# Will this change to a Trainium2 kernel pass its check?

The kernel runs 3 model parts in a row (unet, mamba780, pythia1b) on the 8 cores of one Trainium2 chip. It is written with Tile and Bass and kept as a source tree under src/, which a build step joins into one file. The check builds it, runs it in the instruction-level simulator with the race detector on, and compares the outputs with a reference. The source before the change passes.

## The change

~~~diff
--- a/src/common/kit.py
+++ b/src/common/kit.py
@@ -9,6 +9,6 @@
         self.sections = Sections(tc)
         self.stream = Stream(tc)
         nc = tc.nc
-        self.pid, self.apid, self.ppid = nc.sync.partition_id(), nc.scalar.partition_id(), nc.gpsimd.partition_id()
+        self.pid, self.apid, self.vpid = nc.sync.partition_id(), nc.scalar.partition_id(), nc.vector.partition_id()
         self.arena.pack("const", 0, *consts.PLACES)
 
--- a/src/common/order.py
+++ b/src/common/order.py
@@ -25,6 +25,7 @@
         for c in counts:
             c.n, c.tensors, c.early = 0, [], {}
         self.pe, self.act, self.dve, self.pool, self.aux = counts
+        self.rows = []
     def all_own(self, *tensors):
         for c in (self.pe, self.act, self.dve, self.pool, self.aux):
             if c.n:
--- a/src/common/warm.py
+++ b/src/common/warm.py
@@ -1,8 +1,10 @@
 def warm(k, name, count, bank=7):
+    with k.sections.open(name) as s:
+        busy(k, s, count, bank)
+def busy(k, s, count, bank=7):
     a, T = k.arena, k.nc.tensor
-    with k.sections.open(name) as s:
-        for _ in range(count):
-            ins = T.matmul(a.bank[bank][:, :], lhsT=a["ident"][:, :], rhs=a["blank"][:, :], start=True, stop=True)
-        s.pe.up(ins)
-        s.pe.owns(a["ident"], a["blank"], a.bank[bank])
+    for _ in range(count):
+        ins = T.matmul(a.bank[bank][:, :], lhsT=a["ident"][:, :], rhs=a["blank"][:, :], start=True, stop=True)
+    s.pe.up(ins)
+    s.pe.owns(a["ident"], a["blank"], a.bank[bank])
 
--- a/src/mamba/layer.py
+++ b/src/mamba/layer.py
@@ -14,17 +14,17 @@
     words = mybir.dt.int32
     gather(k.tc, (a["ma.pays"][:, :, :].bitcast(words), a["ma.pay"][:, :].bitcast(words), "R p n -> S p R n", None))
     prep.wrap(k)
-    rows.partial(k, 0, 4)
-    tail.finish(k)
+    tail.finish(k, lambda s: rows.partial(k, s, 0, 5))
+def rest(k, s, part):
+    rows.partial(k, s, *((5, 8), (8, 12))[part])
 def reduce(k):
     a = k.arena
-    rows.partial(k, 4, 9)
-    reduce_columns(k.tc, *((a[f"ma.sum{i}"][:, :], a[f"ma.part{i}"][:, :], "R p (S c) -> S p c") for i in range(3)), stream=ROWS)
+    part, total = a["ma.part"][:, :, :, :].rearrange("p s i c -> p (s i c)"), a["ma.sum"][:, :, :].rearrange("p i c -> p (i c)")
+    reduce_columns(k.tc, (total, part, "R p (S x) -> S p x"), stream=ROWS)
 def rows_out(k):
     a = k.arena
-    rows.finish(k, k.ppid)
-    gather(k.tc, *((a[f"ma.y1.{i}"][:, :], a[f"ma.y1s{i}"][:, :], "R p c -> S p (R c)", None) for i in range(3)), stream=ROWS)
+    rows.finish(k, k.vpid)
+    gather(k.tc, (a["ma.y1"][:, :, :], a["ma.y1s"][:, :, :], "R p i c -> S p i (R c)", None), stream=ROWS)
 def store(k, outs):
-    for i in range(3):
-        k.nc.sync.dma_start(out=outs[1][128 * i : 128 * i + 128, :], in_=k.arena[f"ma.y1.{i}"][:, :])
+    k.nc.sync.dma_start(out=outs[1][:, :].rearrange("(i p) c -> p i c", p=128), in_=k.arena["ma.y1"][:, :, :])
 
--- a/src/mamba/plan.py
+++ b/src/mamba/plan.py
@@ -22,6 +22,6 @@
         ("ma.res", [128, 12, 24], BF16), ("ma.mid", [128, 12, 24], F32), ("ma.tot", [128, 27], F32), ("ma.pay", [128, 342], BF16), ("ma.pays", [128, 8, 342], BF16), ("xp", [128, 16, 24], BF16),
     )
     a.pack("u", 32768, ("ma.acc", [128, VAL + 2, POS], F32))
-    a.pack("u", 32768, *((f"ma.part{i}", [128, 1536], BF16) for i in range(3)), *((f"ma.{n}{i}", [128, 192], BF16) for n in ("sum", "y1s") for i in range(3)))
-    a.pack("u", 32768 + 7680 + 5120 + 3904, *((f"ma.y1.{i}", [128, 1536], BF16) for i in range(3)))
+    a.pack("u", 32768, ("ma.part", [128, 8, 3, 192], BF16), ("ma.sum", [128, 3, 192], BF16), ("ma.y1s", [128, 3, 192], BF16))
+    a.pack("u", 32768 + 7680 + 5120 + 3904, ("ma.y1", [128, 3, 1536], BF16))
 
--- a/src/mamba/rows.py
+++ b/src/mamba/rows.py
@@ -2,37 +2,33 @@
 from concourse import mybir
 from src.mamba.config import GROUP, VAL
 ALU = mybir.AluOpType
-BANKS = (0, 1, 2, 5)
+BANKS = (1, 2, 5, 6)
 RING = len(BANKS)
-def partial(k, first, last):
+def partial(k, s, first, last):
     nc, a = k.nc, k.arena
-    T, V, A, yg, wo = nc.tensor, nc.vector, nc.scalar, a["ma.yg"], a["ma.wo"]
-    with k.sections.open(f"ma.rows{first}") as s:
-        freed = []
-        for at in range(last - first):
-            i, n = divmod(first + at, 3)
-            bank, part = a.bank[BANKS[at % RING]], a[f"ma.part{i}"]
-            if at >= RING:
-                line, count = freed[at - RING]
-                line.hold(T, count)
-            for m in range(VAL):
-                ins = T.matmul(bank[:, :], lhsT=yg[:, m, 128 * i : 128 * i + 128], rhs=wo[:, m, 512 * n : 512 * n + 512], start=m == 0, stop=m == VAL - 1)
-            e, line = (V, s.dve) if at % 2 else (A, s.act)
-            s.pe.hold(e, s.pe.up(ins))
-            freed.append((line, line.up((V.tensor_copy if at % 2 else A.copy)(out=part[:, 512 * n : 512 * n + 512], in_=bank[:, :]))))
-            line.owns(part, bank)
-            s.pe.owns(bank)
-        s.pe.owns(yg, wo)
+    T, A, yg, wo, part = nc.tensor, nc.scalar, a["ma.yg"], a["ma.wo"], a["ma.part"]
+    freed = s.rows
+    for n in range(first, last):
+        at, (i, n) = len(freed), divmod(n, 4)
+        bank = a.bank[BANKS[at % RING]]
+        if at >= RING:
+            s.act.hold(T, freed[at - RING])
+        for m in range(VAL):
+            ins = T.matmul(bank[:, 0:384], lhsT=yg[:, m, 128 * i : 128 * i + 128], rhs=wo[:, m, 384 * n : 384 * n + 384], start=m == 0, stop=m == VAL - 1)
+        s.pe.hold(A, s.pe.up(ins))
+        freed.append(s.act.up(A.copy(out=part[:, 2 * n : 2 * n + 2, i, :], in_=bank[:, 0:384].rearrange("p (s c) -> p s c", c=GROUP))))
+        s.act.owns(bank)
+        s.pe.owns(bank)
+    s.pe.owns(yg, wo)
+    s.act.owns(part)
 def finish(k, pid):
     nc, a = k.nc, k.arena
-    P, tot = nc.gpsimd, a["ma.tot"]
+    V, tot, total, y1s = nc.vector, a["ma.tot"], a["ma.sum"], a["ma.y1s"]
     with k.sections.open("ma.y1") as s:
         for i in range(3):
-            total, y1s, y0 = a[f"ma.sum{i}"], a[f"ma.y1s{i}"], a[f"y0.{i}"]
-            s.pool.up(P.tensor_scalar(out=total[:, :], in0=total[:, :], scalar1=tot[:, 24 + i : 25 + i], scalar2=None, op0=ALU.mult))
-            s.pool.chain(P)
-            s.pool.up(P.tensor_tensor(out=y1s[:, :], in0=total[:, :], in1=y0[:, bass.ds(pid * GROUP, GROUP)], op=ALU.add))
-            s.pool.done(y1s)
-            s.pool.owns(total, y0)
-        s.pool.owns(tot)
+            y0 = a[f"y0.{i}"]
+            s.dve.up(V.scalar_tensor_tensor(
+                out=y1s[:, i, :], in0=total[:, i, :], scalar=tot[:, 24 + i : 25 + i], in1=y0[:, bass.ds(pid * GROUP, GROUP)], op0=ALU.mult, op1=ALU.add))
+            s.dve.owns(y0)
+        s.dve.owns(tot, total, y1s)
 
--- a/src/mamba/tail.py
+++ b/src/mamba/tail.py
@@ -28,11 +28,12 @@
         s.pe.owns(y2, yg, wo, ones)
         s.dve.owns(pay)
         s.all_own(bank)
-def finish(k):
+def finish(k, fill):
     nc, a = k.nc, k.arena
     T, V, pays, tot, xp, res = nc.tensor, nc.vector, a["ma.pays"], a["ma.tot"], a["xp"], a["ma.res"]
     bank = a.bank[SUM]
     with k.sections.open("ma.finish") as s:
+        fill(s)
         preload(k, LOGS)
         for r in range(8):
             ins = T.matmul(bank[:, 0:N], lhsT=a["ident"][:, :], rhs=pays[:, r, 0:N], start=r == 0, stop=r == 7)
--- a/src/pythia/layer.py
+++ b/src/pythia/layer.py
@@ -1,7 +1,7 @@
 from src.common.exchange import gather
 from src.pythia import attend, finish, mlp, norm, qkv
-def enter(k):
-    norm.run(k)
+def enter(k, fill):
+    norm.run(k, fill)
 def project(k):
     qkv.run(k)
 def attention(k):
--- a/src/pythia/norm.py
+++ b/src/pythia/norm.py
@@ -5,7 +5,7 @@
 from src.pythia.plan import at
 ALU = mybir.AluOpType
 SUMS = 0
-def run(k):
+def run(k, fill):
     nc, a = k.nc, k.arena
     T, A, V, P, xp, ones, col = nc.tensor, nc.scalar, nc.vector, nc.gpsimd, a["xp"], a["ones"], a["py.col"]
     x2, mean, var, c, cm, ha, hm, xb = (a["py." + n] for n in ("x2", "mean", "var", "c", "cm", "ha", "hm", "xb"))
@@ -18,6 +18,7 @@
         for t in range(IN):
             ins = T.matmul(bank[:, 0:B], lhsT=ones[:, :], rhs=xp[:, t, :], start=t == 0, stop=t == IN - 1)
         s.pe.hold(V, s.pe.up(ins))
+        fill(s, 0)
         up(V.tensor_scalar_mul(mean[:, :], bank[:, 0:B], 1.0 / CH))
         s.dve.chain(V)
         up(V.tensor_tensor(out=c[:, :, :], in0=xp[:, :, :], in1=each(mean), op=ALU.subtract))
@@ -28,7 +29,9 @@
             ins = T.matmul(bank[:, B : 2 * B], lhsT=ones[:, :], rhs=x2[:, t % 12, :], start=t == 0, stop=t == IN - 1)
         s.pe.hold(A, s.pe.up(ins))
         rsqrt_act(k, s, var[:, :], bank[:, B : 2 * B], 1.0 / CH)
-        s.act.hold(V)
+        scaled = s.act.n
+        fill(s, 1)
+        s.act.hold(V, scaled)
         up(V.tensor_tensor(out=c[:, :, :], in0=c[:, :, :], in1=each(var), op=ALU.mult))
         s.dve.hold(P)
         s.pool.up(P.tensor_tensor(out=cm[:, :, :], in0=c[:, :, :], in1=over("g_m"), op=ALU.mult))
--- a/src/schedule.py
+++ b/src/schedule.py
@@ -38,28 +38,28 @@
     unet_load.queries(k, ins)
     consts.scan(k)
     unet_setup.spread(k, 7)
-    warm(k, "warm1", 10)
+    warm(k, "warm1", 14)
     unet.conv1(k)
     gate(a["un.H1b1"])
     unet_load.values(k, ins)
     unet_load.output(k, ins)
     mamba_load.steps(k, ins)
     unet_setup.columns(k)
-    mamba_setup.vectors(k, 7)
-    warm(k, "warm2", 10)
+    mamba_setup.vectors(k, 6)
+    warm(k, "warm2", 6)
     unet.conv2(k)
-    pythia_setup.vectors(k, 7)
-    warm(k, "warm3", 10)
+    pythia_setup.vectors(k, 6)
+    warm(k, "warm3", 8)
     gate(a["un.H0b1"])
     mamba_load.inputs(k, ins)
     pythia_load.keys(k, ins)
     mamba_load.outputs(k, ins)
     pythia_load.cache(k, ins)
     unet.attention(k)
-    warm(k, "warm4", 8)
+    warm(k, "warm4", 12)
     unet.finish(k)
     pythia_setup.turn_keys(k, 0, 6)
-    warm(k, "warm5", 8)
+    warm(k, "warm5", 24)
     gate(a["y0.3"])
     pythia_load.attention(k, ins)
     pythia_load.up(k, ins)
@@ -68,7 +68,7 @@
     mamba.body(k)
     pythia_load.down(k, ins)
     mamba.share(k)
-    pythia.enter(k)
+    pythia.enter(k, lambda s, part: mamba.rest(k, s, part))
     mamba.reduce(k)
     pythia.project(k)
     pythia.attention(k)
--- a/src/unet/conv.py
+++ b/src/unet/conv.py
@@ -1,5 +1,6 @@
 from concourse import mybir
 from src.common.tables import SILU, preload
+from src.common.warm import busy
 from src.unet import norm
 from src.unet.config import ROW, TAPS
 ALU = mybir.AluOpType
@@ -23,15 +24,17 @@
             for odd in (0, 1):
                 for j in range(TAPS):
                     for t in range(ROW // 2):
+                        first = residual is None and odd == j == t == 0
                         last = odd == 1 and j == TAPS - 1 and t == ROW // 2 - 1
-                        first = residual is None and odd == j == t == 0
                         ins = T.matmul(acc, lhsT=H[i // 2][odd][:, t, 128 * (i % 2) + j : 128 * (i % 2) + j + 128], rhs=w[:, j, 2 * t + odd, :], start=first, stop=last)
+                if odd == 0 and i:
+                    turn(i - 1)
             made.append(s.pe.up(ins))
             evacuate(i)
-            if i:
-                turn(i - 1)
         turn(3)
+        busy(k, s, 4)
         norm.apply(k, s, which, n, silu)
+        busy(k, s, 10)
         s.pe.owns(*H[0], *H[1], w, y, *([residual] if residual is not None else []))
         s.dve.owns(y, bias)
         for i in range(4):
~~~

## Review

How do the counters up, hold, chain, owns and done work in src/common/order.py, and where does the added rows list live?

~~~text
$ cat -n src/common/order.py | sed -n '1,45p'
1	from contextlib import contextmanager
2	SETS = 6
3	LINES = ("pe", "act", "dve", "pool", "aux")
4	def views(tensors):
5	    return [t[:] for t in {t.name: t for t in tensors}.values()]
6	class Count:
7	    def __init__(self, tc, name):
8	        self.sem, self.n, self.tensors, self.early = tc.alloc_semaphore(name), 0, [], {}
9	    def up(self, ins, by=1):
10	        ins.then_inc(self.sem, by)
11	        self.n += by
12	        return self.n
13	    def hold(self, engine, n=None):
14	        n = self.n if n is None else n
15	        if n > 0:
16	            engine.wait_ge(self.sem, n)
17	    def owns(self, *tensors):
18	        self.tensors += tensors
19	    def done(self, *tensors):
20	        self.early.setdefault(self.n, []).extend(tensors)
21	    def chain(self, engine):
22	        self.hold(engine)
23	class Section:
24	    def __init__(self, counts):
25	        for c in counts:
26	            c.n, c.tensors, c.early = 0, [], {}
27	        self.pe, self.act, self.dve, self.pool, self.aux = counts
28	    def all_own(self, *tensors):
29	        for c in (self.pe, self.act, self.dve, self.pool, self.aux):
30	            if c.n:
31	                c.owns(*tensors)
32	class Sections:
33	    def __init__(self, tc):
34	        self.tc, self.turn = tc, 0
35	        self.sets = [[Count(tc, f"{line}{i}") for line in LINES] for i in range(SETS)]
36	    @contextmanager
37	    def open(self, name):
38	        counts = self.sets[self.turn % SETS]
39	        self.turn += 1
40	        done, s = {}, Section(counts)
41	        with self.tc.tile_critical(name=name, done=done):
42	            yield s
43	            for c in counts:
44	                for n, tensors in sorted({**c.early, **({c.n: c.early.get(c.n, []) + c.tensors} if c.n else {})}.items()):
45	                    done[(c.sem, n)] = views(tensors)
~~~

The counters share one semaphore per line across a section, and rows starts empty in each Section. What do the other waits of ma.finish in src/mamba/tail.py depend on, and which banks does it use besides SUM?

~~~text
$ cat -n src/mamba/tail.py | sed -n '1,55p'
1	from concourse import mybir
2	from src.common.arena import F32
3	from src.common.norm import rsqrt_act
4	from src.common.tables import LOGS, preload
5	from src.mamba.config import INNER, POS, TAIL, VAL
6	ALU = mybir.AluOpType
7	PART, SUM = 3, 4
8	N = 12 * TAIL
9	SQ = TAIL + 3
10	def squares(pay):
11	    return pay.bitcast(F32)[..., N // 2 : N // 2 + SQ]
12	def partial(k):
13	    nc, a = k.nc, k.arena
14	    T, V, y2, yg, wo, ones, pay = nc.tensor, nc.vector, a["ma.y2"], a["ma.yg"], a["ma.wo"], a["ones"], a["ma.pay"]
15	    bank, last = a.bank[PART], slice(POS - TAIL, POS)
16	    with k.sections.open("ma.partial") as s:
17	        for m in range(VAL):
18	            T.matmul(bank[:, N : N + TAIL], lhsT=ones[:, :], rhs=y2[:, m, last], start=m == 0, stop=m == VAL - 1)
19	        for i in range(3):
20	            for m in range(VAL):
21	                T.matmul(bank[:, N + TAIL + i : N + TAIL + i + 1], lhsT=y2[:, m, 128 * i : 128 * i + 128], rhs=ones[:, 0:1], start=m == 0, stop=m == VAL - 1)
22	        for n in range(12):
23	            for m in range(VAL):
24	                ins = T.matmul(bank[:, TAIL * n : TAIL * n + TAIL], lhsT=wo[:, m, 128 * n : 128 * n + 128], rhs=yg[:, m, last], start=m == 0, stop=m == VAL - 1)
25	        s.pe.hold(V, s.pe.up(ins))
26	        s.dve.up(V.tensor_copy(out=pay[:, 0:N], in_=bank[:, 0:N]))
27	        s.dve.up(V.tensor_copy(out=squares(pay[:, :]), in_=bank[:, N : N + SQ]))
28	        s.pe.owns(y2, yg, wo, ones)
29	        s.dve.owns(pay)
30	        s.all_own(bank)
31	def finish(k):
32	    nc, a = k.nc, k.arena
33	    T, V, pays, tot, xp, res = nc.tensor, nc.vector, a["ma.pays"], a["ma.tot"], a["xp"], a["ma.res"]
34	    bank = a.bank[SUM]
35	    with k.sections.open("ma.finish") as s:
36	        preload(k, LOGS)
37	        for r in range(8):
38	            ins = T.matmul(bank[:, 0:N], lhsT=a["ident"][:, :], rhs=pays[:, r, 0:N], start=r == 0, stop=r == 7)
39	        s.pe.up(ins)
40	        s.dve.up(V.tensor_reduce(out=tot[:, :], in_=squares(pays[:, :, :]).rearrange("p r c -> p c r"), axis=mybir.AxisListType.X, op=ALU.add))
41	        s.dve.hold(nc.scalar)
42	        rsqrt_act(k, s, tot[:, :], tot[:, :], 1.0 / INNER)
43	        s.act.hold(V)
44	        s.pe.hold(V)
45	        sums = bank[:, 0:N].rearrange("p (n t) -> p n t", t=TAIL)
46	        scale = tot[:, 0:TAIL].unsqueeze(1).to_broadcast([128, 12, TAIL])
47	        mid = a["ma.mid"]
48	        s.dve.up(V.tensor_tensor(out=mid[:, :, :], in0=sums, in1=scale, op=ALU.mult))
49	        s.dve.chain(V)
50	        s.dve.up(V.tensor_tensor(out=xp[:, 0:12, :], in0=mid[:, :, :], in1=res[:, :, :], op=ALU.add))
51	        s.dve.chain(V)
52	        s.dve.up(V.tensor_copy(out=xp[:, 12:16, :], in_=xp[:, 0:4, :]))
53	        s.pe.owns(a["ident"])
54	        s.dve.owns(xp, mid, res)
55	        s.all_own(pays, tot, bank)
~~~

The change runs the rows fill inside the section of src/pythia/norm.py, which no printed line has shown whole. Which holds without a count, which banks and which tiles does that section use?

~~~text
$ cat -n src/pythia/norm.py | sed -n '1,53p'
1	from concourse import mybir
2	from src.common.norm import rsqrt_act
3	from src.common.tables import LOGS, preload
4	from src.pythia.config import B, CH, IN
5	from src.pythia.plan import at
6	ALU = mybir.AluOpType
7	SUMS = 0
8	def run(k):
9	    nc, a = k.nc, k.arena
10	    T, A, V, P, xp, ones, col = nc.tensor, nc.scalar, nc.vector, nc.gpsimd, a["xp"], a["ones"], a["py.col"]
11	    x2, mean, var, c, cm, ha, hm, xb = (a["py." + n] for n in ("x2", "mean", "var", "c", "cm", "ha", "hm", "xb"))
12	    bank = a.bank[SUMS]
13	    over = lambda n: col[:, at(n)[0] : at(n)[1]].unsqueeze(2).to_broadcast([128, IN, B])
14	    each = lambda t: t[:, :].unsqueeze(1).to_broadcast([128, IN, B])
15	    with k.sections.open("py.norm") as s:
16	        preload(k, LOGS)
17	        up = s.dve.up
18	        for t in range(IN):
19	            ins = T.matmul(bank[:, 0:B], lhsT=ones[:, :], rhs=xp[:, t, :], start=t == 0, stop=t == IN - 1)
20	        s.pe.hold(V, s.pe.up(ins))
21	        up(V.tensor_scalar_mul(mean[:, :], bank[:, 0:B], 1.0 / CH))
22	        s.dve.chain(V)
23	        up(V.tensor_tensor(out=c[:, :, :], in0=xp[:, :, :], in1=each(mean), op=ALU.subtract))
24	        s.dve.chain(V)
25	        up(V.tensor_tensor(out=x2[:, :, :], in0=c[:, 0:12, :], in1=c[:, 0:12, :], op=ALU.mult))
26	        s.dve.hold(T)
27	        for t in range(IN):
28	            ins = T.matmul(bank[:, B : 2 * B], lhsT=ones[:, :], rhs=x2[:, t % 12, :], start=t == 0, stop=t == IN - 1)
29	        s.pe.hold(A, s.pe.up(ins))
30	        rsqrt_act(k, s, var[:, :], bank[:, B : 2 * B], 1.0 / CH)
31	        s.act.hold(V)
32	        up(V.tensor_tensor(out=c[:, :, :], in0=c[:, :, :], in1=each(var), op=ALU.mult))
33	        s.dve.hold(P)
34	        s.pool.up(P.tensor_tensor(out=cm[:, :, :], in0=c[:, :, :], in1=over("g_m"), op=ALU.mult))
35	        s.pool.chain(P)
36	        s.pool.up(P.tensor_tensor(out=hm[:, :, :], in0=cm[:, :, :], in1=over("b_m"), op=ALU.add))
37	        s.dve.chain(V)
38	        up(V.tensor_tensor(out=xb[:, :, :], in0=c[:, :, :], in1=over("g_a"), op=ALU.mult))
39	        s.dve.chain(V)
40	        up(V.tensor_tensor(out=ha[:, :, :], in0=xb[:, :, :], in1=over("b_a"), op=ALU.add))
41	        s.pe.owns(xp, x2, ones, bank)
42	        s.act.owns(var, bank)
43	        s.pool.owns(col, c, cm, hm)
44	        s.dve.owns(xp, x2, mean, var, c, xb, ha, col, bank)
45	def residual(k):
46	    nc, a = k.nc, k.arena
47	    P, xb, col = nc.gpsimd, a["py.xb"], a["py.col"]
48	    over = lambda n: col[:, at(n)[0] : at(n)[1]].unsqueeze(2).to_broadcast([128, IN, B])
49	    with k.sections.open("py.residual") as s:
50	        s.pool.up(P.tensor_tensor(out=xb[:, :, :], in0=a["xp"][:, :, :], in1=over("b_o"), op=ALU.add))
51	        s.pool.chain(P)
52	        s.pool.up(P.tensor_tensor(out=xb[:, :, :], in0=xb[:, :, :], in1=over("b_down"), op=ALU.add))
53	        s.pool.owns(xb, a["xp"], col)
~~~

The change adds busy calls and moves turn in src/unet/conv.py. What do evacuate and turn wait for, and which banks are the accumulators in?

~~~text
$ cat -n src/unet/conv.py | sed -n '1,39p'
1	from concourse import mybir
2	from src.common.tables import SILU, preload
3	from src.unet import norm
4	from src.unet.config import ROW, TAPS
5	ALU = mybir.AluOpType
6	def run(k, name, H, w, bias, residual, y, which, n, silu):
7	    nc, a = k.nc, k.arena
8	    ident, T = a["ident"], nc.tensor
9	    with k.sections.open(name) as s:
10	        if silu:
11	            preload(k, SILU)
12	        made, copied = [], []
13	        def evacuate(i):
14	            s.pe.hold(nc.vector, made[i])
15	            copied.append(s.dve.up(nc.vector.tensor_tensor(out=y[:, i, :], in0=a.bank[i][:, 0:160], in1=bias[:, :], op=ALU.add)))
16	        def turn(i):
17	            s.dve.hold(T, copied[i])
18	            norm.turn(k, s, y, i)
19	        for i in range(4):
20	            acc = a.bank[i][:, 0:160]
21	            if residual is not None:
22	                T.matmul(acc, lhsT=ident[:, :], rhs=residual[:, i, :], start=True, stop=False)
23	            for odd in (0, 1):
24	                for j in range(TAPS):
25	                    for t in range(ROW // 2):
26	                        last = odd == 1 and j == TAPS - 1 and t == ROW // 2 - 1
27	                        first = residual is None and odd == j == t == 0
28	                        ins = T.matmul(acc, lhsT=H[i // 2][odd][:, t, 128 * (i % 2) + j : 128 * (i % 2) + j + 128], rhs=w[:, j, 2 * t + odd, :], start=first, stop=last)
29	            made.append(s.pe.up(ins))
30	            evacuate(i)
31	            if i:
32	                turn(i - 1)
33	        turn(3)
34	        norm.apply(k, s, which, n, silu)
35	        s.pe.owns(*H[0], *H[1], w, y, *([residual] if residual is not None else []))
36	        s.dve.owns(y, bias)
37	        for i in range(4):
38	            s.pe.owns(a.bank[i])
39	            s.dve.owns(a.bank[i])
~~~

The change's conv section calls norm.apply between two busy runs on bank 7. Which banks and waits does src/unet/norm.py use in turn and apply?

~~~text
$ cat -n src/unet/norm.py | sed -n '1,67p'
1	from concourse import mybir
2	from src.common.norm import rsqrt
3	from src.common.tables import SILU, preload
4	from src.unet.config import EPS, HALF, SIDE
5	ALU = mybir.AluOpType
6	ACT = mybir.ActivationFunctionType
7	TURN, MIX = (4, 5), 6
8	def turn(k, s, src, i):
9	    nc, st = k.nc, k.arena["un.st"]
10	    s.dve.hold(nc.tensor)
11	    for j in (0, 1):
12	        half = k.arena.half(TURN[j])
13	        ins = nc.tensor.transpose(out=half[0:HALF, 128 * i : 128 * i + 128], in_=src[:, i, j::2], identity=k.arena["ident"][:, :])
14	    s.pe.hold(nc.vector, s.pe.up(ins))
15	    for j in (0, 1):
16	        s.dve.up(nc.vector.bn_stats(out=st[:, 2 * i + j, :], in_=k.arena.half(TURN[j])[0:HALF, 128 * i : 128 * i + 128]))
17	def apply(k, s, which, n, silu):
18	    nc, a = k.nc, k.arena
19	    st, mv, gm, ga, var, A, B = (a["un." + n] for n in ("st", "mv", "gm", "ga", "var", "A", "B"))
20	    gain, bias = a[f"un.g{which}"], a[f"un.b{which}"]
21	    T = [a.half(b) for b in TURN]
22	    dve, V, P = s.dve, nc.vector, nc.gpsimd
23	    dve.chain(V)
24	    dve.up(V.bn_aggr(out=mv[:, :], in_=st[:, :, :].rearrange("p a b -> p (a b)")))
25	    dve.chain(V)
26	    mean = mv[:, 0:1]
27	    dve.up(V.scalar_tensor_tensor(out=mv[:, 1:2], in0=mean, scalar=mean, in1=mv[:, 1:2], op0=ALU.mult, op1=ALU.add))
28	    dve.hold(nc.tensor)
29	    mix = a.bank[MIX]
30	    s.pe.up(nc.tensor.matmul(mix[0:HALF, 0:2], lhsT=a["gmix"][:, :], rhs=mv[:, :], start=True, stop=True))
31	    s.pe.hold(V)
32	    dve.up(V.tensor_copy(out=gm[:, :], in_=mix[0:HALF, 0:2]))
33	    dve.chain(V)
34	    mean = gm[:, 0:1]
35	    dve.up(V.scalar_tensor_tensor(out=var[:, :], in0=mean, scalar=mean, in1=gm[:, 1:2], op0=ALU.mult, op1=ALU.subtract, reverse1=True))
36	    dve.hold(P)
37	    rsqrt(k, s, var[:, :], var[:, :], EPS)
38	    dve.up(V.tensor_scalar(out=ga[:, :], in0=gain[:, :], scalar1=mean, scalar2=None, op0=ALU.mult))
39	    dve.chain(V)
40	    s.pool.hold(V)
41	    dve.up(V.tensor_scalar(out=A[:, :], in0=gain[:, :], scalar1=var[:, 0:1], scalar2=None, op0=ALU.mult))
42	    dve.up(V.scalar_tensor_tensor(out=B[:, :], in0=ga[:, :], scalar=var[:, 0:1], in1=bias[:, :], op0=ALU.mult, op1=ALU.subtract, reverse1=True))
43	    ready = dve.n
44	    dve.hold(nc.scalar, ready)
45	    for b, h in enumerate("ab"):
46	        for j in (0, 1):
47	            hs, src = a[f"un.hs{n}{h}{j}"], T[j][0:HALF, 255 * b : 255 * b + 257]
48	            out = hs[:, 1 - b : SIDE - b]
49	            if silu or j == 0:
50	                func = ACT.Silu if silu else ACT.Identity
51	                s.act.up(nc.scalar.activation(out=out, in_=src, func=func, bias=B[:, j : j + 1], scale=A[:, j : j + 1]))
52	                s.act.done(hs)
53	            else:
54	                dve.hold(V, ready)
55	                dve.up(V.tensor_scalar(out=out, in0=src, scalar1=A[:, j : j + 1], scalar2=B[:, j : j + 1], op0=ALU.mult, op1=ALU.add))
56	                dve.done(hs)
57	    s.all_own(A, B, a.bank[TURN[0]], a.bank[TURN[1]])
58	    s.pool.owns(var)
59	    dve.owns(st, mv, gm, ga, var, gain, bias, a.bank[MIX])
60	    s.pe.owns(mv, a["gmix"], a["ident"], a.bank[MIX])
61	def first(k, x, n):
62	    with k.sections.open("un.norm1") as s:
63	        preload(k, SILU)
64	        for i in range(4):
65	            turn(k, s, x, i)
66	        apply(k, s, 1, n, True)
67	        s.pe.owns(x)
~~~

The change packs ma.part, ma.sum, ma.y1s and ma.y1 as whole tiles in zone u. Who else lies at those offsets in src/mamba/plan.py?

~~~text
$ cat -n src/mamba/plan.py | sed -n '1,26p'
1	from src.common.arena import BF16, F32
2	from src.mamba.config import IN, MINE, POS, VAL
3	ROWS = 35
4	G_A, G_O, TAP = 0, 12, 15
5	def tap(m, j):
6	    return TAP + 3 * j + m if m < VAL else TAP + 12 + 2 * j + m - VAL
7	def weights(a):
8	    a.pack("w1", 0, ("ma.wu", [128, IN, MINE + 256], BF16), ("ma.wz", [128, IN, MINE], BF16), ("ma.h", [128, IN, POS], BF16))
9	    a.pack("w2", 0, ("ma.wdt", [128, IN, 6], BF16), ("ma.wo", [128, VAL, 1536], BF16))
10	    a.pack(
11	        "vec", 2560,
12	        ("ma.rows", [ROWS, 128], BF16), ("ma.col", [128, ROWS], F32), ("ma.head", [1, 18], BF16), ("ma.per", [128, 12], F32), ("ma.skip", [128, 3], F32), ("ma.na", [128, 6], F32),
13	    )
14	def place(a):
15	    at = a.pack("u", 32768, ("ma.xs", [128, 3, 1280], BF16), ("ma.free", [128, 4512], BF16))
16	    at = a.pack("u", at, ("ma.uc", [128, VAL + 2, POS], BF16), ("ma.sg", [128, VAL, POS], BF16), ("ma.vd", [128, 3, MINE], BF16), ("ma.link", [128, 768], BF16))
17	    at = a.pack("u", at, ("ma.fade", [128, 6, 768], BF16), ("ma.y", [128, VAL, POS], BF16), ("ma.y2", [128, VAL, POS], BF16), ("ma.yg", [128, VAL, POS], BF16))
18	    a.pack(
19	        "u", at,
20	        ("ma.R3", [96, POS], BF16), ("ma.run", [6, POS], F32), ("ma.lo", [6, POS], BF16),
21	        ("ma.ss", [128, 3, 2], F32), ("ma.rs", [128, 3], F32), ("ma.dt", [128, 3, 6], F32), ("ma.dta", [128, 3, 6], F32), ("ma.d3", [128, 3, 18], BF16), ("ma.nrun", [128, 3, 6], F32),
22	        ("ma.res", [128, 12, 24], BF16), ("ma.mid", [128, 12, 24], F32), ("ma.tot", [128, 27], F32), ("ma.pay", [128, 342], BF16), ("ma.pays", [128, 8, 342], BF16), ("xp", [128, 16, 24], BF16),
23	    )
24	    a.pack("u", 32768, ("ma.acc", [128, VAL + 2, POS], F32))
25	    a.pack("u", 32768, *((f"ma.part{i}", [128, 1536], BF16) for i in range(3)), *((f"ma.{n}{i}", [128, 192], BF16) for n in ("sum", "y1s") for i in range(3)))
26	    a.pack("u", 32768 + 7680 + 5120 + 3904, *((f"ma.y1.{i}", [128, 1536], BF16) for i in range(3)))
~~~

Which pythia tiles lie in zone u in src/pythia/plan.py, and at which offsets?

~~~text
$ cat -n src/pythia/plan.py | sed -n '1,32p'
1	from src.common.arena import BF16, F32
2	from src.pythia.config import B, EARLY, HEAD, IN, PART, PAST, UP
3	VECTORS = (("g_a", IN), ("b_a", IN), ("g_m", IN), ("b_m", IN), ("b_o", IN), ("b_down", IN), ("b_up", UP), ("b_q", PART), ("b_k", PART), ("b_v", PART))
4	ROWS = sum(n for _, n in VECTORS)
5	def at(name):
6	    first = 0
7	    for n, rows in VECTORS:
8	        if n == name:
9	            return first, first + rows
10	        first += rows
11	def weights(a):
12	    a.pack("w3", 0, *((f"py.{n}", [128, IN, HEAD], BF16) for n in ("wq", "wk", "wv")), ("py.wo", [128, PART, 2048], BF16))
13	    a.pack("kv", 0, ("py.keys", [128, PART, B, PAST], BF16), ("py.v", [128, B, HEAD], BF16))
14	    a.pack("w3", 0, ("py.raw", [128, B, HEAD], BF16))
15	    a.pack("u", 0, ("py.wup", [128, IN, 1024], BF16))
16	    a.pack("w1", 0, ("py.wdown0", [128, EARLY, 2048], BF16), ("py.wdown1", [128, UP - EARLY, 2048], BF16))
17	    a.pack(
18	        "vec", 3200,
19	        ("py.rows", [ROWS, 128], BF16), ("py.col", [128, ROWS], F32), ("py.turn", [128, 2], BF16), ("py.bq", [128, PART], F32),
20	    )
21	def place(a):
22	    small = [128, PART, B]
23	    a.pack(
24	        "u", 59456,
25	        ("py.x2", [128, 12, B], BF16), ("py.mean", [128, B], F32), ("py.var", [128, B], F32), ("py.c", [128, IN, B], F32), ("py.cm", [128, IN, B], F32),
26	        ("py.ha", [128, IN, B], BF16), ("py.hm", [128, IN, B], BF16), ("py.q", small, BF16), ("py.k", small, BF16), ("py.vn", small, F32), ("py.kq", small, F32),
27	        ("py.sT", [128, B], F32), ("py.nm", [B, 1], F32), ("py.tot", [B, 1], F32), ("py.e", [B, PAST + 1], F32), ("py.p", [B, PAST + 1], BF16),
28	        ("py.pT", [128, B], BF16), ("py.dg", [B, B], BF16), ("py.t", small, F32), ("py.mix", small, BF16), ("py.pre", [128, UP, B], F32), ("py.hid", [128, UP, B], BF16),
29	        ("py.xb", [128, IN, B], F32), ("py.part", [128, IN, B], BF16), ("py.y", [128, IN, B], BF16),
30	    )
31	    a.pack("w2", 0, ("py.all", [128, 8, IN * B], BF16))
32	    a.pack("kv", 0, ("py.rowsout", [B, 2048], BF16))
~~~

In src/mamba/plan.py as changed, ma.part ends at 32768+9216=41984, before ma.y1 at 49472. py.norm now has act increments from rsqrt_act before the second fill. Which act, dve and pool counts do rsqrt and rsqrt_act in src/common/norm.py raise and wait for?

~~~text
$ cat -n src/common/norm.py | sed -n '1,17p'
1	from concourse import mybir
2	ALU = mybir.AluOpType
3	ACT = mybir.ActivationFunctionType
4	def rsqrt(k, s, out, src, eps, scale=1.0):
5	    P = k.nc.gpsimd
6	    n, w = out.shape[0], out.free_size()
7	    s.pool.up(P.tensor_scalar(out=out, in0=src, scalar1=scale, scalar2=eps, op0=ALU.mult, op1=ALU.add))
8	    s.pool.chain(P)
9	    power = k.arena["power"]
10	    s.pool.owns(power)
11	    return s.pool.up(P.tensor_tensor(out=out, in0=out, in1=power[0:n, 0:w], op=ALU.pow))
12	def rsqrt_act(k, s, out, src, scale):
13	    A, eps = k.nc.scalar, k.arena["eps5"]
14	    s.act.up(A.activation(out=out, in_=src, func=ACT.Ln, bias=eps[0 : out.shape[0], :], scale=scale))
15	    s.act.chain(A)
16	    s.act.owns(eps)
17	    return s.act.up(A.activation(out=out, in_=out, func=ACT.Exp, scale=-0.5))
~~~

rsqrt_act raises act twice, so scaled covers its Exp. Do gather and reduce_columns in src/common/exchange.py accept one operand, and what do they hand the pattern to?

~~~text
$ cat -n src/common/exchange.py | sed -n '1,14p'
1	from concourse.alu_op_type import AluOpType
2	GROUPS = [list(range(8))]
3	ARRIVALS = 16
4	def gather(tc, *parts, stream=None):
5	    with tc.collective(replica_groups=GROUPS, shared_outs=[p[0] for p in parts], sems=len(parts), stream=stream) as cc:
6	        counts = [cc.remote_dma_broadcast_einops(dst, src, remote_sem=sem, repeat=pattern, sizes=sizes) for sem, (dst, src, pattern, sizes) in zip(cc.sems, parts)]
7	        for sem, n, part in zip(cc.sems, counts, parts):
8	            assert n == ARRIVALS
9	            cc.wait_inc(sem, n, acquire=[part[0]])
10	def reduce_columns(tc, *parts, stream=None):
11	    with tc.collective(replica_groups=GROUPS, shared_outs=[p[0] for p in parts], shared_ins=[p[1] for p in parts], sems=len(parts), stream=stream) as cc:
12	        counts = [cc.remote_dma_broadcast_einops(dst, src, remote_sem=sem, reduce=pattern, op=AluOpType.add) for sem, (dst, src, pattern) in zip(cc.sems, parts)]
13	        for sem, n, (dst, src, _) in zip(cc.sems, counts, parts):
14	            cc.wait_inc(sem, n, acquire=[dst], acquire_for_writing=[src])
~~~

gather and reduce_columns hand the pattern to remote_dma_broadcast_einops, and gather asserts 16 arrivals. The merged patterns remain open. Which library lines show a reduce or repeat pattern with split and merged axes?

~~~text
$ grep -rnE '(repeat|reduce)=f?"[A-Za-z (){}]+->|-> ?S p|does not encode|bytes per (run|element|descriptor)|contiguous.*(destination|strict_dest)|strict_dest.*(contig|rais|refus)' lib/concourse
(library or docs, not printed)
~~~

mesh.py line 263 uses the same column form with middle axes for repeat, which matches the new gather, and a column split for reduce. Memory, banks and counts rest on the printed lines; layouts rest on a like form in mesh.py. Does the changed kernel pass the check?

## Verdict

1. The change moves the row products into ma.finish and py.norm, merges the row tiles and the broadcasts within each of their collectives, moves ma.y1 to DVE, and puts PE filler and earlier turns in conv.
2. Memory: ma.part ends at 32768+9216=41984, where part0 to part2 ended; ma.sum and ma.y1s end at 44288, below ma.y1 at 49472, which ends at 58688, below the Pythia tiles at 59456. Nothing new is shared.
3. Banks: the rows use 1, 2, 5, 6; ma.finish sums in 4 (tail.py line 7), py.norm in 0 (norm.py line 7). From the fifth product on, PE waits for the act count of the copy four earlier.
4. Counts: each counter is raised by one engine in these sections. V waits at scaled, taken after the Exp in rsqrt_act, and later copies cannot delay it. owns is keyed at final counts, so Tile orders the reduce after the copies.
5. conv: turn(i-1) transposes into banks 4 and 5 while bank i, 1 to 3, accumulates, so no group is broken; PE's wait in turn is for DVE work issued earlier, and DVE's evacuation holds for the count of the finished product, so no cycle arises. Bank 7 is listed by busy.
6. Columns: each block of 384 is two groups of 192, so S, i, c agree with the gather back.
7. Open: the encoding of the merged patterns (mesh.py has a like form) and the DVE register offset; both likely work, and weigh most.

Forecast: passes.

## The check

~~~text
tile_stack_unet_mamba780_pythia1b.py: 43 modules, 1612 lines
Relative error of output 0 in the simulator: 3.511e-03
Relative error of output 1 in the simulator: 5.359e-03
Relative error of output 2 in the simulator: 5.941e-03
1 passed
~~~

## What the pass rests on

The run passed with relative errors of 3.511e-03, 5.359e-03 and 5.941e-03, which does not show which order carries it. The ring wait in rows.partial is taken away here, with the banks and the copies left alone. Does the race detector report PE overwriting a bank whose ACT copy is not ordered before it?

In src/mamba/rows.py the act wait on PE keeps product at from overwriting the bank that the copy of product at - 4 still reads. Both fills go through four banks: ma.finish makes five products there and py.norm makes seven, so bank 1 is reused within each section, whose own instructions get no waits on each other from Tile. Without the wait PE's start matmul and ACT's copy touch the same PSUM bank with nothing between them, and the run should end in a data race named RaceCondition on that bank.

~~~diff
--- a/src/mamba/rows.py
+++ b/src/mamba/rows.py
@@ -11,8 +11,6 @@
     for n in range(first, last):
         at, (i, n) = len(freed), divmod(n, 4)
         bank = a.bank[BANKS[at % RING]]
-        if at >= RING:
-            s.act.hold(T, freed[at - RING])
         for m in range(VAL):
             ins = T.matmul(bank[:, 0:384], lhsT=yg[:, m, 128 * i : 128 * i + 128], rhs=wo[:, m, 384 * n : 384 * n + 384], start=m == 0, stop=m == VAL - 1)
         s.pe.hold(A, s.pe.up(ins))
~~~

The build should succeed, and the simulator likely stops with a RaceCondition between a PE matmul write and an ACT copy read of bank1, at the fifth product, in ma.finish.

~~~text
tile_stack_unet_mamba780_pythia1b.py: 43 modules, 1610 lines
E   concourse.bass_interp.WorkerRaceCondition: Worker process crashed during simulation: 1 (exit code 1), 2 (exit code 1), 3 (exit code 1), 4 (exit code 1), 5 (exit code 1), 6 (exit code 1), 7 (exit code 1), 8 (exit code 1)
E   Worker 1 raised bass_rust.PsumBankConflict: PSUM bank conflict (core 0): PE WRITE(bank1) and the earlier Activation READ(bank1) both use PSUM bank 1, partitions 0-31, and nothing orders them: the earlier instruction is Activation instruction #94 and engine PE is only synchronized with Activation instructions through #93. Two engines may not access one 2048-byte PSUM bank within the same 32-partition quadrant at the same time, reads included and whether or not their bytes overlap (here partitions 0-127 on Activation and 0-127 on PE): the bank is one single-ported RAM per partition and the hardware does not arbitrate. On trn2 the NEFF runs to completion and NRT reports TRAINIUM_NC_ERROR_TYPE_PSUM_COLLISION (NRT_EXEC_COMPLETED_WITH_ERR, code 1004), a colliding read can return corrupted data and a colliding Activation or DVE write is mostly dropped; measured for every pairing of a PE write, an Activation read or write and a DVE read or write in one block, clean across quadrants and across banks. Order the two with a semaphore wait, or put them on different banks. (neuron-cc's schedul
E   Prior Instruction I-2288 : ACT TensorCopy wait:S[pe0]>=37 out=[dt.bfloat16@timed_kernel/ma_part_229_set:[[4608, 128], [576, 2], [1, 192]]] in=[dt.float32@bank1_set:[[512, 128], [1, 384]]]  update:S[act4]++1 layer=timed_kernel
E   Current Instruction I-2304 :  PE Matmult out=[dt.float32@bank1_set:[[512, 128], [1, 384]]] in=[dt.bfloat16@timed_kernel/ma_wo_196_set:[[4608, 128], [1, 384]], dt.bfloat16@timed_kernel/ma_yg_212_set+128:[[1152, 128], [1, 128]]] start_tensor_calc=True stop_tensor_calc=False tile_size=(128, 128) tile_position=(0, 0)  layer=timed_kernel
E   Prior READ AP: PhysicalAccessPattern(ap=[[512, 128], [1, 384]], offset=0, dtype=dt.float32, dynamic_ap_info=None, memref='bank1', memsetref='bank1_set', shape_register=None, bass_ap=None)
E   Current WRITE AP: PhysicalAccessPattern(ap=[[512, 128], [1, 384]], offset=0, dtype=dt.float32, dynamic_ap_info=None, memref='bank1', memsetref='bank1_set', shape_register=None, bass_ap=None)
E   Prior Instruction Traceback:
E     File "test_sim_stack_unet_mamba780_pythia1b.py", line 1161, in test_tile_stack_unet_mamba780_pythia1b
E       _rtest()
E     File "test_sim_stack_unet_mamba780_pythia1b.py", line 867, in test_tile_stack_unet_mamba780_pythia1b
E       _ret = tile_stack_unet_mamba780_pythia1b_kernel(tc, ins, outs)
E     File "src/main.py:15, in tile_stack_unet_mamba780_pythia1b_kernel
E       schedule__run(tc, ins, outs)
E     File "src/schedule.py:70, in schedule__run
E       mamba_layer__share(k)
E     File "src/mamba/layer.py:17, in mamba_layer__share
E       mamba_tail__finish(k, lambda s: mamba_rows__partial(k, s, 0, 5))
E     File "src/mamba/tail.py:36, in mamba_tail__finish
E       fill(s)
E     File "src/mamba/layer.py:17, in <lambda>
E       mamba_tail__finish(k, lambda s: mamba_rows__partial(k, s, 0, 5))
E     File "src/mamba/rows.py:17, in mamba_rows__partial
E       freed.append(s.act.up(A.copy(out=part[:, 2 * n : 2 * n + 2, i, :], in_=bank[:, 0:384].rearrange("p (s c) -> p s c", c=mamba_config__GROUP))))
E   Current Instruction Traceback:
E     File "test_sim_stack_unet_mamba780_pythia1b.py", line 1161, in test_tile_stack_unet_mamba780_pythia1b
E       _rtest()
E     File "test_sim_stack_unet_mamba780_pythia1b.py", line 867, in test_tile_stack_unet_mamba780_pythia1b
E       _ret = tile_stack_unet_mamba780_pythia1b_kernel(tc, ins, outs)
E     File "src/main.py:15, in tile_stack_unet_mamba780_pythia1b_kernel
E       schedule__run(tc, ins, outs)
E     File "src/schedule.py:70, in schedule__run
E       mamba_layer__share(k)
E     File "src/mamba/layer.py:17, in mamba_layer__share
E       mamba_tail__finish(k, lambda s: mamba_rows__partial(k, s, 0, 5))
E     File "src/mamba/tail.py:36, in mamba_tail__finish
E       fill(s)
E     File "src/mamba/layer.py:17, in <lambda>
E       mamba_tail__finish(k, lambda s: mamba_rows__partial(k, s, 0, 5))
E     File "src/mamba/rows.py:15, in mamba_rows__partial
E       ins = T.matmul(bank[:, 0:384], lhsT=yg[:, m, 128 * i : 128 * i + 128], rhs=wo[:, m, 384 * n : 384 * n + 384], start=m == 0, stop=m == mamba_config__VAL - 1)
E   (The other workers' errors are in this exception's `raised`, and on stderr.)
1 failed
~~~

## Why

In src/mamba/rows.py, partial sends its products through four PSUM banks, and from the fifth product of a section on, PE waits on the act semaphore for the copy four products earlier. The changed kernel passed with this wait. With the wait alone removed, the run failed in ma.finish at the fifth product: worker 1 raised PsumBankConflict, under WorkerRaceCondition, because nothing ordered PE's matmul write to bank1 after ACT's earlier read of it for the copy into ma.part. The runs do not isolate the merged broadcasts, the scaled wait in py.norm, the vector register offset or the conv changes.

To carry away: in the source before and in the version that passed, PE waited for the earlier copy before refilling a row bank within a section, and the changed kernel failed without that wait.

Read before the verdict: src/common/order.py:1-45, src/mamba/tail.py:1-55, src/pythia/norm.py:1-53, src/unet/conv.py:1-39, src/unet/norm.py:1-67, src/mamba/plan.py:1-26, src/pythia/plan.py:1-32, src/common/norm.py:1-17, src/common/exchange.py:1-14.
